# Will this change to a Trainium2 kernel pass its check?

The kernel runs 3 model parts in a row (persimmon, moonl, qwen317) on the 8 cores of one Trainium2 chip. It is written with Tile and Bass and kept as a source tree under src/, which a build step joins into one file. The check builds it, runs it in the instruction-level simulator with the race detector on, and compares the outputs with a reference. The source before the change passes.

## The change

~~~diff
--- a/src/persimmon/norm_in.py
+++ b/src/persimmon/norm_in.py
@@ -8,20 +8,21 @@
     job.touch(m.norm_cols16, m.norm_cols)
     hold(job.dve, *job.norm_cols_marks)
     job.norm_cols_ready = job.V.tick(job.dve.tensor_copy(m.norm_cols[:], m.norm_cols16[:]))
-def norm_tile(job, t, on_act=False):
-    m, dve = job.mem, job.dve
-    x = m.x[:, t, :]
-    if on_act:
-        job.touch(m.room4, m.norm_junk)
-        less, scale, ready = layer_stats_on_act(job, x, WIDTH, EPS, m.room4, m.norm_junk[:], [job.x_marks[t], job.room4_read])
-        hold(dve, ready)
-        job.room4_read = normed = job.V.tick(dve.tensor_scalar(x, x, less, scale, Op.add, Op.mult))
-        return normed
+def norm_tile(job, t):
+    m, dve, x = job.mem, job.dve, job.mem.x[:, t, :]
     job.touch(m.room)
     hold(dve, job.x_marks[t])
     mean, scale, ready = layer_stats(job, [x[:, 512 * i : 512 * i + 512] for i in range(4)], EPS, m.room)
     hold(dve, ready)
     return job.V.tick(dve.tensor_scalar(x, x, mean, scale, Op.subtract, Op.mult))
+def stats_on_act(job, t):
+    m = job.mem
+    job.touch(m.room4, m.norm_junk)
+    return layer_stats_on_act(job, m.x[:, t, :], WIDTH, EPS, m.room4, m.norm_junk[:], [job.x_marks[t]])
+def apply_stats(job, t, less, scale, ready):
+    x = job.mem.x[:, t, :]
+    hold(job.dve, ready)
+    return job.V.tick(job.dve.tensor_scalar(x, x, less, scale, Op.add, Op.mult))
 def flip_tiles(job, tiles, normed, banks, every):
     m, pe, width = job.mem, job.pe, 128 * len(tiles)
     per_bank, marks = 1024 // width, []
--- a/src/persimmon/opening.py
+++ b/src/persimmon/opening.py
@@ -4,8 +4,6 @@
 from src.persimmon.qkv import project, project_one
 from src.persimmon.rotate import Rotation, spread_rows
 from src.persimmon.rotate import tables as turn_tables
-SOON = (0, 1, 2)
-LATE = (3, 4, 5)
 class Opening:
     def __init__(self, job, vectors):
         m = self.mem = job.mem
@@ -21,11 +19,10 @@
         self.own = [plan.load_own_rows(job, half, ()) for half in range(2)]
         self.flip_banks, job.v_marks, job.qkT_marks = m.ring(6, 7), [None] * 6, [None] * 6
         self.rotation, self.sets, self.full, self.normed, self.flipped = Rotation(job), {}, {}, {}, {}
-        job.room4_read = None
     def banks(self, t):
         return self.mem.banks[t % 3], self.mem.banks[3 + t % 3]
-    def norm(self, t, on_act=False):
-        self.normed[t] = norm_in.norm_tile(self.job, t, on_act)
+    def norm(self, t):
+        self.normed[t] = norm_in.norm_tile(self.job, t)
     def turn_over(self, tiles, every):
         marks = norm_in.flip_tiles(self.job, tiles, [self.normed[t] for t in tiles], self.flip_banks, every)
         self.flipped.update(dict.fromkeys(tiles, marks))
@@ -43,34 +40,44 @@
         job, m = self.job, self.mem
         self.norm(0)
         norm_in.columns(job)
-        for t in (0, 1):
-            self.turn_over((t,), 2)
-            self.one(t, 0)
-            self.one(t, 1)
-            self.norm(t + 1)
+        self.turn_over((0,), 2)
+        self.one(0, 0)
+        spread_rows(job, self.rows.landed(), (m.banks[2], m.banks[5]))
+        turn_tables(job)
+        self.one(0, 1)
+        self.norm(1)
+        self.turn_over((1,), 2)
+        self.one(1, 0)
+        self.one(1, 1)
+        self.norm(2)
         self.one(0, 2)
         self.one(1, 2)
-        spread_rows(job, self.rows.landed(), (m.banks[2], m.banks[5]))
-        turn_tables(job)
         self.begin(0)
         self.turn_over((2,), 2)
         for which in range(3):
             self.one(2, which)
         self.norm(3)
         self.begin(1)
+        stats = norm_in.stats_on_act(job, 4)
+        self.norm(5)
         self.finish(0)
-        self.norm(5)
-        self.norm(4, on_act=True)
+        self.turn_over((3,), 2)
+        self.all(3)
         self.begin(2)
         self.finish(1)
-        self.turn_over(LATE, 4)
-        for t in LATE:
-            self.all(t)
-            self.flip(t - 3)
-            self.finish(t - 1)
-            if t < 5:
-                self.begin(t)
+        self.normed[4] = norm_in.apply_stats(job, 4, *stats)
+        self.turn_over((4, 5), 4)
+        self.flip(0)
+        self.all(4)
+        self.begin(3)
+        self.finish(2)
+        self.flip(1)
+        self.all(5)
+        self.begin(4)
+        self.finish(3)
+        self.flip(2)
         tables.vectors(job, self.vectors)
+        self.finish(4)
         self.flip(3)
         self.begin(5)
         self.flip(4)
--- a/src/schedule.py
+++ b/src/schedule.py
@@ -32,7 +32,7 @@
     m_plan.load_projections(job, [projected])
     steps = p_attention.begin(job).tiles(range(6), sender(job))
     advance(steps, 3)
-    keep(job, m.banks[7], 14)
+    keep(job, m.banks[7], 4)
     opening.close(m.banks[7])
     return opening.own, steps
 def persimmon_attention_up(job):
@@ -101,8 +101,6 @@
         projection = m_project.Projection(job)
         with job.section():
             ready = m_enter.latent(job, 0, own, flipped, m.banks[6])
-            m_plan.load_down(job, [lowered])
-            q_plan.load_keys(job, [lowered])
             m_project.turn_tables(job, m.banks[4], [lowered])
             lat = m_enter.flip_latent(job, 0, ready, m.banks[7])
         x.gather(m.latent0[:], lat[:])
@@ -124,17 +122,18 @@
         with job.section():
             advance(steps, 2)
             projection.banks, projection.swap_banks = m.ring(0, 1, 7), m.ring(4)
-            job.result([m.tokens1], [projection.queries(1)])
+            asked = projection.queries(1)
+            job.result([m.tokens1], [asked])
             projection.arrange(1)
             full = projection.keys_values(1)
-            q_plan.load_weights(job, [full])
-            q_plan.load_small(job, [full])
-    return attention, steps
+            m_plan.load_down(job, [lowered, asked])
+            q_plan.load_keys(job, [lowered, asked])
+    return attention, steps, full
 def send_y0(job, buffer, half):
     rows = getattr(job.mem, f"rows{half}")
     job.exchange.to_first(lambda r: buffer[r], rows[:])
     job.sp.dma_start(buffer[0], rows[:])
-def moonl_attention(job, attention, steps):
+def moonl_attention(job, attention, steps, projected):
     m, x = job.mem, job.exchange
     received = numbered(m, "recv", range(5))
     narrow = lambda t: t[:, : m_config.WIDTH]
@@ -168,12 +167,14 @@
         job.act.preload_act_table_set("silu_and_others")
         for half in range(2):
             with job.section():
-                if half == 0:
-                    q_prepare.tables(job)
                 full = gate_up.blocks(half, range(m_config.HIDDEN_BLOCKS))
                 job.result([getattr(m, f"tokens{half}")], [full])
                 if half:
                     q_plan.load_values(job, [full])
+                    q_prepare.tables(job)
+                else:
+                    q_plan.load_weights(job, [projected])
+                    q_plan.load_small(job, [projected])
     return gate_up, y0
 def moonl_down(job, gate_up):
     m, x = job.mem, job.exchange
@@ -222,8 +223,7 @@
     q_plan.place(job.mem)
     with job.tc.manual_schedule():
         persimmon_attention_up(job)
-        attention, steps = persimmon_down_moonl_entry(job)
-        gate_up, y0 = moonl_attention(job, attention, steps)
+        gate_up, y0 = moonl_attention(job, *persimmon_down_moonl_entry(job))
         y1 = moonl_down(job, gate_up)
         with job.tc.If(job.rank < 1):
             for half in range(2):
~~~

## Review

The diff moves spread_rows and turn_tables in src/persimmon/opening.py to before the second and third projections of tile 0. Which banks, tiles and marks do the opening's methods use, and what stands after the hunk?

~~~text
$ cat -n src/persimmon/opening.py | sed -n '1,80p'
1	from src.common import norms, tables
2	from src.common.stream import Batch
3	from src.persimmon import norm_in, plan
4	from src.persimmon.qkv import project, project_one
5	from src.persimmon.rotate import Rotation, spread_rows
6	from src.persimmon.rotate import tables as turn_tables
7	SOON = (0, 1, 2)
8	LATE = (3, 4, 5)
9	class Opening:
10	    def __init__(self, job, vectors):
11	        m = self.mem = job.mem
12	        self.job, self.vectors = job, vectors
13	        plan.load_inputs(job)
14	        tables.build(job)
15	        self.rows = Batch(job, job.act, "rows_landed")
16	        plan.load_rows(job, self.rows)
17	        job.act.preload_act_table_set("natural_log_exp_and_others")
18	        norms.constants(job)
19	        plan.load_weights(job)
20	        plan.load_bias_rows(job)
21	        self.own = [plan.load_own_rows(job, half, ()) for half in range(2)]
22	        self.flip_banks, job.v_marks, job.qkT_marks = m.ring(6, 7), [None] * 6, [None] * 6
23	        self.rotation, self.sets, self.full, self.normed, self.flipped = Rotation(job), {}, {}, {}, {}
24	        job.room4_read = None
25	    def banks(self, t):
26	        return self.mem.banks[t % 3], self.mem.banks[3 + t % 3]
27	    def norm(self, t, on_act=False):
28	        self.normed[t] = norm_in.norm_tile(self.job, t, on_act)
29	    def turn_over(self, tiles, every):
30	        marks = norm_in.flip_tiles(self.job, tiles, [self.normed[t] for t in tiles], self.flip_banks, every)
31	        self.flipped.update(dict.fromkeys(tiles, marks))
32	    def one(self, t, which):
33	        self.full[t] = project_one(self.job, t, which, self.flipped[t], self.banks(t)[which == 2])
34	    def all(self, t):
35	        self.full[t] = project(self.job, t, self.flipped[t], *self.banks(t))
36	    def begin(self, t):
37	        self.sets[t] = self.rotation.begin(t, self.full[t], *self.banks(t))
38	    def finish(self, t):
39	        self.rotation.finish(self.sets[t])
40	    def flip(self, t, bank=None):
41	        self.rotation.flip(t, self.sets[t], bank or self.flip_banks.next())
42	    def projections(self):
43	        job, m = self.job, self.mem
44	        self.norm(0)
45	        norm_in.columns(job)
46	        for t in (0, 1):
47	            self.turn_over((t,), 2)
48	            self.one(t, 0)
49	            self.one(t, 1)
50	            self.norm(t + 1)
51	        self.one(0, 2)
52	        self.one(1, 2)
53	        spread_rows(job, self.rows.landed(), (m.banks[2], m.banks[5]))
54	        turn_tables(job)
55	        self.begin(0)
56	        self.turn_over((2,), 2)
57	        for which in range(3):
58	            self.one(2, which)
59	        self.norm(3)
60	        self.begin(1)
61	        self.finish(0)
62	        self.norm(5)
63	        self.norm(4, on_act=True)
64	        self.begin(2)
65	        self.finish(1)
66	        self.turn_over(LATE, 4)
67	        for t in LATE:
68	            self.all(t)
69	            self.flip(t - 3)
70	            self.finish(t - 1)
71	            if t < 5:
72	                self.begin(t)
73	        tables.vectors(job, self.vectors)
74	        self.flip(3)
75	        self.begin(5)
76	        self.flip(4)
77	        return self.full[5]
78	    def close(self, bank):
79	        self.finish(5)
80	        self.flip(5, bank)
~~~

The opening uses banks t % 3 and 3 + t % 3 per tile and banks 6 and 7 for flips (lines 22 to 26). The diff now calls begin(3) before finish(2), where lines 67 to 72 finished first. Which tiles and waits do Rotation, spread_rows and tables, imported at lines 5 and 6, use?

~~~text
$ cat -n src/persimmon/rotate.py | sed -n '1,80p'
1	from concourse import mybir
2	from src.common.norms import inverse_root
3	from src.common.order import Ring, hold
4	from src.persimmon.config import EPS, HEAD, SCALE, TILES, TURN
5	Op, Act = mybir.AluOpType, mybir.ActivationFunctionType
6	AX = mybir.AxisListType
7	PARTS = ((slice(0, TURN), slice(TURN, 2 * TURN), -1.0), (slice(TURN, 2 * TURN), slice(0, TURN), 1.0))
8	def spread_rows(job, landed, banks):
9	    m, pe = job.mem, job.pe
10	    job.touch(m.ones, m.small_rows, m.qkv_bias, m.head_gain, *(b.pair for b in banks))
11	    job.ones_ready = job.V.tick(job.dve.memset(m.ones[:], 1.0))
12	    hold(pe, job.ones_ready, landed)
13	    pe.matmul(banks[0].f32, m.ones[:1, :], m.small_rows[:, :512], start=True, stop=True)
14	    full = job.P.tick(pe.matmul(banks[1].f32[:, :384], m.ones[:1, :], m.small_rows[:, 512:], start=True, stop=True))
15	    hold(job.dve, full)
16	    banks[0].free = job.V.tick(job.dve.tensor_copy(m.qkv_bias[:, :512], banks[0].f32))
17	    hold(job.act, full)
18	    job.act.activation(m.qkv_bias[:, 512:], banks[1].f32[:, :256], Act.Copy)
19	    gains = m.head_gain[:].rearrange("p j e -> p (j e)")
20	    banks[1].free = job.A.tick(job.act.activation(gains, banks[1].f32[:, 256:384], Act.Copy))
21	    job.spread_marks = [banks[0].free, banks[1].free, landed]
22	def tables(job):
23	    m, pool, G = job.mem, job.pool, job.G
24	    job.touch(m.turn_a, m.turn_b, m.angles, m.head_gain)
25	    hold(pool, *job.spread_marks)
26	    cos, sin = m.angles[:, 0], m.angles[:, 1]
27	    for j, scale in ((0, SCALE), (1, 1.0)):
28	        every = lambda cut: m.head_gain[:, j, cut].unsqueeze(1).broadcast_to([128, TILES, cut.stop - cut.start])
29	        rest = slice(2 * TURN, HEAD)
30	        for to, other, sign in PARTS:
31	            pool.tensor_tensor(m.turn_a[:, :, j, to], cos, every(to), Op.mult)
32	            last = G.tick(pool.tensor_tensor(m.turn_b[:, :, j, to], sin, every(other), Op.mult))
33	            hold(pool, last)
34	            last = G.tick(pool.tensor_scalar(m.turn_b[:, :, j, to], m.turn_b[:, :, j, to], sign * scale, None, Op.mult))
35	        last = G.tick(pool.tensor_copy(m.turn_a[:, :, j, rest], every(rest)))
36	        if scale != 1.0:
37	            hold(pool, last)
38	            last = G.tick(pool.tensor_scalar(m.turn_a[:, :, j, :], m.turn_a[:, :, j, :], scale, None, Op.mult))
39	    job.turn_ready = last
40	class Scratch:
41	    def __init__(self, m, i):
42	        self.qk, self.turned, self.squares = (getattr(m, f"{n}{i}") for n in ("qk", "turned", "squares"))
43	        self.crossed, self.qkr, self.sums = (getattr(m, f"{n}{i}") for n in ("crossed", "qkr", "qk_sums"))
44	        self.tensors = (self.qk, self.turned, self.squares, self.crossed, self.qkr, self.sums)
45	        self.squared = self.reduced = self.summed = self.flipped = self.ready = None
46	class Rotation:
47	    def __init__(self, job):
48	        self.job, self.sets = job, Ring([Scratch(job.mem, i) for i in range(2)])
49	    def begin(self, t, full, qk_bank, v_bank):
50	        job, m, s = self.job, self.job.mem, self.sets.next()
51	        dve, act, pool = job.dve, job.act, job.pool
52	        job.touch(m.qkv_bias, m.v, m.turn_a, m.turn_b, qk_bank.pair, v_bank.pair, *s.tensors)
53	        hold(dve, full, s.squared, s.summed, *job.spread_marks)
54	        flat = s.qk[:].rearrange("p h e -> p (h e)")
55	        qk = qk_bank.free = job.V.tick(dve.tensor_tensor(flat, qk_bank.f32, m.qkv_bias[:, :512], Op.add))
56	        hold(act, qk, s.reduced)
57	        s.squared = job.A.tick(act.activation(s.squares[:], s.qk[:], Act.Square))
58	        v_bank.free = job.V.tick(dve.tensor_tensor(m.v[:, t, :], v_bank.f32[:, :256], m.qkv_bias[:, 512:], Op.add))
59	        job.v_marks[t] = v_bank.free
60	        four = lambda ap: ap.rearrange("p (j h) e -> p j h e", j=2)
61	        spread = lambda ap: ap.unsqueeze(2).broadcast_to([128, 2, 4, ap.shape[-1]])
62	        hold(pool, qk, job.turn_ready, s.ready)
63	        turned = job.G.tick(pool.tensor_tensor(four(s.turned[:]), four(s.qk[:]), spread(m.turn_a[:, t]), Op.mult))
64	        for to, other, _ in PARTS:
65	            crossed = four(s.crossed[:, :, to])
66	            last = job.G.tick(pool.tensor_tensor(crossed, four(s.qk[:, :, other]), spread(m.turn_b[:, t, :, to]), Op.mult))
67	        hold(pool, turned, last)
68	        both = s.turned[:, :, : 2 * TURN]
69	        s.summed = job.G.tick(pool.tensor_tensor(both, both, s.crossed[:], Op.add))
70	        return s
71	    def finish(self, s):
72	        job, dve = self.job, self.job.dve
73	        sums, scale = s.sums[:, :8], s.sums[:, 8:]
74	        hold(dve, s.squared)
75	        s.reduced = job.V.tick(dve.tensor_reduce(sums, s.squares[:], AX.X, Op.add))
76	        ready = inverse_root(job, scale, sums, 1.0 / HEAD, EPS, s.reduced)
77	        hold(dve, ready, s.summed, s.flipped)
78	        out = s.qkr[:].rearrange("p (h e) -> p h e", h=8)
79	        spread = scale.unsqueeze(2).broadcast_to([128, 8, HEAD])
80	        s.ready = job.V.tick(dve.tensor_tensor(out, s.turned[:], spread, Op.mult))
~~~

Rotation has two scratch sets (line 48), so finish(t) must precede begin(t+2); the new order keeps that. spread_rows uses banks 2 and 5 and tables reads angles on Pool. Still open are room4, the early spread_rows, the moved loads and the moved q_prepare.tables. From the schedule.py hunks: what do the loads, marks and sections look like around them?

~~~text
$ cat -n src/schedule.py | sed -n '22,101p'
22	from src.qwen317 import prepare as q_prepare
23	from src.qwen317 import project as q_project
24	def numbered(m, name, numbers):
25	    return [getattr(m, f"{name}{i}") for i in numbers]
26	def sender(job):
27	    return lambda tile: getattr(job.mem, f"send{tile % 3}")
28	def persimmon_opening(job):
29	    m = job.mem
30	    opening = p_opening.Opening(job, p_plan.VECTORS + m_plan.VECTORS + q_plan.VECTORS)
31	    projected = opening.projections()
32	    m_plan.load_projections(job, [projected])
33	    steps = p_attention.begin(job).tiles(range(6), sender(job))
34	    advance(steps, 3)
35	    keep(job, m.banks[7], 14)
36	    opening.close(m.banks[7])
37	    return opening.own, steps
38	def persimmon_attention_up(job):
39	    m, x = job.mem, job.exchange
40	    received = numbered(m, "recv", range(6))
41	    with job.section():
42	        own, steps = persimmon_opening(job)
43	    with x.block([*(r[:] for r in received), m.gathered0[:], m.gathered1[:]], sends=8):
44	        for t in range(6):
45	            if t == 4:
46	                with job.section():
47	                    advance(steps, 1)
48	                    p_middle.flip_half(job, 0, normed, (m.banks[0], m.banks[1]))
49	                x.gather(m.gathered0[:], m.flipped0[:])
50	            with job.section():
51	                if t == 3:
52	                    advance(steps, 3)
53	                    normed = p_middle.norm_rows(job, 0, own[0], m.ring(0, 1, 7))
54	                _, rows, copies = finish(steps)
55	                job.result([rows], copies)
56	            x.scatter(received[t][:], rows[:])
57	        assert next(steps, None) is None
58	        up = p_mlp.Up(job)
59	        with job.section():
60	            up.blocks(0, range(0, 1))
61	            normed = p_middle.norm_rows(job, 1, own[1], m.ring(6, 7))
62	            up.blocks(0, range(1, 4))
63	            p_middle.flip_half(job, 1, normed, (m.banks[4], m.banks[5]))
64	        x.gather(m.gathered1[:], m.flipped1[:])
65	        with job.section():
66	            up.blocks(0, range(4, 8))
67	        with job.section():
68	            raised = up.blocks(1, range(8))
69	            m_plan.load_gate_up(job, [raised])
70	            m_plan.load_attention(job, [raised])
71	            m_attention.silence_copy(job)
72	    job.up_ready = up.ready
73	def own_rows(job, half):
74	    return getattr(job.mem, f"rows{half}")[: m_config.rows(half), : m_config.WIDTH]
75	def enter_moonl(job, half):
76	    m = job.mem
77	    job.tail_marks[half] = p_tail.rows_out(job, half, m.ring(6, 7))[-1:]
78	    return m_enter.norm(job, half, own_rows(job, half), job.tail_marks[half], m.entry_normed)
79	def persimmon_down_moonl_entry(job):
80	    m, x = job.mem, job.exchange
81	    received = numbered(m, "recv", range(6))
82	    gathers = [m.tokens0, m.tokens1, m.latent0, m.latent1]
83	    job.tail_marks, job.normed2_read, job.latn_read = [None, None], None, None
84	    flips = (m.banks[4], m.banks[5])
85	    with x.block([*(r[:] for r in received), *(g[:] for g in gathers)], sends=10):
86	        banks = m.ring(0, 1, 2, 3)
87	        for t in range(6):
88	            rows = sender(job)(t)
89	            with job.section():
90	                if t == 3:
91	                    m_project.widen_angles(job)
92	                if t == 4:
93	                    normed = enter_moonl(job, 0)
94	                copies, lowered = p_mlp.down(job, t, rows, banks, (job.up_ready, *job.wdn_marks))
95	                job.result([rows], copies)
96	            x.scatter(received[t][:], rows[:])
97	            if t == 4:
98	                with job.section():
99	                    own, flipped = m_enter.flip(job, 0, m.entry_normed, normed, "moonl_g_a", flips)
100	                x.gather(m.tokens0[:], own[:])
101	        projection = m_project.Projection(job)
~~~

Below line 101 the diff moves load_down, load_keys, load_weights, load_small and q_prepare.tables between sections. Which mark does each load wait on, and what stands around it in this file?

~~~text
$ cat -n src/schedule.py | sed -n '102,181p'
102	        with job.section():
103	            ready = m_enter.latent(job, 0, own, flipped, m.banks[6])
104	            m_plan.load_down(job, [lowered])
105	            q_plan.load_keys(job, [lowered])
106	            m_project.turn_tables(job, m.banks[4], [lowered])
107	            lat = m_enter.flip_latent(job, 0, ready, m.banks[7])
108	        x.gather(m.latent0[:], lat[:])
109	        with job.section():
110	            job.result([m.tokens0], [projection.queries(0)])
111	            projection.arrange(0)
112	            normed = enter_moonl(job, 1)
113	        with job.section():
114	            projection.keys_values(0)
115	            own, flipped = m_enter.flip(job, 1, m.entry_normed, normed, "moonl_g_a", flips)
116	        x.gather(m.tokens1[:], own[:])
117	        attention = m_attention.begin(job, projection.marks)
118	        steps = attention.tiles(range(5), sender(job))
119	        with job.section():
120	            ready = m_enter.latent(job, 1, own, flipped, m.banks[6])
121	            advance(steps, 4)
122	            lat = m_enter.flip_latent(job, 1, ready, m.banks[7])
123	        x.gather(m.latent1[:], lat[:])
124	        with job.section():
125	            advance(steps, 2)
126	            projection.banks, projection.swap_banks = m.ring(0, 1, 7), m.ring(4)
127	            job.result([m.tokens1], [projection.queries(1)])
128	            projection.arrange(1)
129	            full = projection.keys_values(1)
130	            q_plan.load_weights(job, [full])
131	            q_plan.load_small(job, [full])
132	    return attention, steps
133	def send_y0(job, buffer, half):
134	    rows = getattr(job.mem, f"rows{half}")
135	    job.exchange.to_first(lambda r: buffer[r], rows[:])
136	    job.sp.dma_start(buffer[0], rows[:])
137	def moonl_attention(job, attention, steps):
138	    m, x = job.mem, job.exchange
139	    received = numbered(m, "recv", range(5))
140	    narrow = lambda t: t[:, : m_config.WIDTH]
141	    y0 = [job.nc.dram_tensor(f"y0_rows{half}", [8, 48, 2048], BF16) for half in range(2)]
142	    buffers = [*(r[:] for r in received), m.tokens0[:], m.tokens1[:], *(y[:, :, :] for y in y0)]
143	    with x.block(buffers, sends=9):
144	        for t in range(5):
145	            with job.section():
146	                _, rows, copies = finish(steps)
147	                job.result([rows], copies)
148	            x.scatter(narrow(received[t]), narrow(rows))
149	            if t == 3:
150	                with job.section():
151	                    normed = m_middle.norm_rows(job, 0, m.ring(0, 1))
152	        assert next(steps, None) is None
153	        with job.section():
154	            q_prepare.clear(job, [attention.read])
155	            job.key_marks = [None] * 8
156	            q_prepare.flip_keys(job, range(8), m.ring(2, 3))
157	            own, _ = m_enter.flip(job, 0, m.middle_normed, normed, "moonl_g_m", (m.banks[4], m.banks[5]))
158	        x.gather(m.tokens0[:], own[:])
159	        with job.section():
160	            normed = m_middle.norm_rows(job, 1, m.ring(0, 1))
161	            q_prepare.flip_keys(job, range(8, 16), m.ring(2, 3))
162	        gate_up = m_mlp.GateUp(job)
163	        with job.section():
164	            own, _ = m_enter.flip(job, 1, m.middle_normed, normed, "moonl_g_m", (m.banks[4], m.banks[5]))
165	        x.gather(m.tokens1[:], own[:])
166	        for half in range(2):
167	            send_y0(job, y0[half], half)
168	        job.act.preload_act_table_set("silu_and_others")
169	        for half in range(2):
170	            with job.section():
171	                if half == 0:
172	                    q_prepare.tables(job)
173	                full = gate_up.blocks(half, range(m_config.HIDDEN_BLOCKS))
174	                job.result([getattr(m, f"tokens{half}")], [full])
175	                if half:
176	                    q_plan.load_values(job, [full])
177	    return gate_up, y0
178	def moonl_down(job, gate_up):
179	    m, x = job.mem, job.exchange
180	    received = numbered(m, "recv", range(6))
181	    narrow = lambda t: t[:, : m_config.WIDTH]
~~~

Keys still load in lines 102 to 131 before flip_keys at line 156, but which queues and bytes the moved loads use was not shown. From the calls q_plan.load_weights, load_small, load_keys and q_prepare.tables: which files define them and place their tiles?

~~~text
$ grep -rnE 'def (load_\w+|tables|turn_tables|clear|flip_keys|place|keep|layer_stats\w*|build|landed)\(|room4|norm_junk|\broom\b|"?angles\b' src
src/qwen317/plan.py:10:def place(mem):
src/qwen317/plan.py:37:def load_keys(job, after):
src/qwen317/plan.py:42:def load_values(job, after):
src/qwen317/plan.py:47:def load_weights(job, after):
src/qwen317/plan.py:56:def load_small(job, after):
src/qwen317/prepare.py:5:def flip_keys(job, sequences, banks):
src/qwen317/prepare.py:24:def tables(job):
src/qwen317/prepare.py:37:def clear(job, after):
src/moonl/project.py:6:def widen_angles(job):
src/moonl/project.py:8:    job.touch(m.angles2, m.wide_angles)
src/moonl/project.py:12:            dst = m.wide_angles[:, j, :, 32 * part : 32 * part + 32]
src/moonl/project.py:15:def turn_tables(job, bank, after):
src/moonl/project.py:17:    job.touch(m.turn2_0, m.turn2_1, m.wide_angles, m.table16, bank.pair)
src/moonl/project.py:21:            last = pe.transpose(bank.b16[:, 128 * t : 128 * t + 128], m.wide_angles[:, j, t, :], job.ident)
src/moonl/plan.py:15:def place(mem):
src/moonl/plan.py:44:    put("own_angles", (48, 2, 2, 32), BF16, 210848, (1, 7))
src/moonl/plan.py:48:    put("wide_angles", (128, 2, 5, 128), BF16, 176896, (5, 7))
src/moonl/plan.py:56:def load_projections(job, after):
src/moonl/plan.py:58:    job.touch(m.wq2, m.wkv, m.wlift, m.angles2, m.own_angles, m.odd_flag)
src/moonl/plan.py:75:            job.angle2_marks.append(load(m.own_angles[at : at + 16, half, j, :], own))
src/moonl/plan.py:78:def load_attention(job, after):
src/moonl/plan.py:83:def load_gate_up(job, after):
src/moonl/plan.py:92:def load_down(job, after):
src/moonl/enter.py:10:    room = m.room3
src/moonl/enter.py:11:    job.touch(normed, room)
src/moonl/enter.py:13:    squared = job.A.tick(job.act.activation(normed[:n, :], src, Act.Square, accum_out=room[:n, 0:1]))
src/moonl/enter.py:14:    scaled = inverse_root(job, room[:n, 1:2], room[:n, 0:1], 1.0 / WIDTH, EPS, squared)
src/moonl/enter.py:16:    return job.V.tick(job.dve.tensor_scalar(normed[:n, :], src, room[:n, 1:2], None, Op.mult))
src/moonl/enter.py:26:    lat, room, spin = m.latn, m.room3, m.lat32
src/moonl/enter.py:27:    job.touch(own, m.wkv, lat, room, spin, m.own_angles, bank.pair)
src/moonl/enter.py:33:    squared = job.A.tick(act.activation(lat[:n, :LATENT], bank.f32[:n, :LATENT], Act.Square, accum_out=room[:n, 2:3]))
src/moonl/enter.py:34:    scaled = inverse_root(job, room[:n, 3:4], room[:n, 2:3], 1.0 / LATENT, EPS, squared)
src/moonl/enter.py:36:    dve.tensor_scalar(lat[:n, :LATENT], bank.f32[:n, :LATENT], room[:n, 3:4], None, Op.mult)
src/moonl/enter.py:37:    cos, sin = m.own_angles[:n, half, 0, :], m.own_angles[:n, half, 1, :]
src/schedule.py:91:                    m_project.widen_angles(job)
src/common/warm.py:2:def keep(job, bank, n):
src/common/arena.py:19:    def place(self, name, shape, dtype, at, phases):
src/common/stream.py:20:    def landed(self):
src/common/tables.py:9:def build(job):
src/common/attend.py:7:def place(mem, prefix, at, phases):
(78 lines in all)
~~~

The list shows q_plan's place and its loads in src/qwen317/plan.py, lines 10 to 56, but not yet room4's place. Which bytes, phases and waits do load_keys, load_weights, load_small and load_values take?

~~~text
$ cat -n src/qwen317/plan.py | sed -n '8,75p'
8	}
9	VECTORS = ["qwen317_g_a"]
10	def place(mem):
11	    put = mem.place
12	    put("kcache", (128, 16, 512), BF16, 106496, (7, 11))
13	    put("wqkv3", (128, 16, 512), BF16, 57344, (8, 11))
14	    put("wo3", (128, 2, 2048), BF16, 49152, (8, 11))
15	    put("vcache", (128, 16, 4, 128), BF16, 73728, (10, 11))
16	    put("spread_q", (128, 16, 32), BF16, 98304, (9, 11))
17	    put("spread_p", (128, 4, 16, 32), BF16, 99328, (9, 11))
18	    put("gain3", (32, 2, 128), BF16, 206432, (8, 11))
19	    put("angles3", (32, 2, 64), BF16, 206944, (8, 11))
20	    put("turn3", (32, 2, 2, 128), F32, 207200, (8, 11))
21	    put("pick", (32, 2), F32, 209248, (8, 11))
22	    put("x3", (16, 2048), F32, 0, (11, 11))
23	    put("h3", (16, 2048), BF16, 8192, (11, 11))
24	    put("h3T", (128, 16, 32), BF16, 23424, (11, 11))
25	    put("qk3", (32, 2, 128), F32, 12800, (11, 11))
26	    put("v3", (32, 128), F32, 13824, (11, 11))
27	    put("turned3", (32, 2, 128), F32, 14336, (11, 11))
28	    put("crossed3", (32, 2, 128), F32, 15360, (11, 11))
29	    put("junk3", (32, 128), F32, 16384, (11, 11))
30	    put("qkr3", (32, 2, 128), BF16, 16896, (11, 11))
31	    put("stats3", (32, 16), F32, 17408, (11, 11))
32	    put("p3", (32, 512), BF16, 17472, (11, 11))
33	    put("mix3", (32, 128), F32, 18496, (11, 11))
34	    put("mixr3", (32, 128), BF16, 19008, (11, 11))
35	    put("mixT3", (128, 32), BF16, 19264, (11, 11))
36	    put("y3", (16, 2048), BF16, 19328, (11, 11))
37	def load_keys(job, after):
38	    m = job.mem
39	    job.touch(m.kcache)
40	    src = job.ins["qwen317_k_past"].rearrange("b o (p j) e -> p (b o) (j e)", j=4)
41	    job.kcache_marks = [job.stream.load(m.kcache[:, 4 * i : 4 * i + 4, :], src[:, 4 * i : 4 * i + 4], after) for i in range(4)]
42	def load_values(job, after):
43	    m = job.mem
44	    job.touch(m.vcache)
45	    src = job.ins["qwen317_v_past"].rearrange("b o (p j) e -> p (b o) j e", j=4)
46	    job.vcache_marks = [job.stream.load(m.vcache[:, 4 * i : 4 * i + 4], src[:, 4 * i : 4 * i + 4], after) for i in range(4)]
47	def load_weights(job, after):
48	    m, load = job.mem, job.stream.load
49	    job.touch(m.wqkv3, m.wo3)
50	    job.wqkv3_marks = []
51	    for n, at, width in (("q", 0, 256), ("k", 256, 128), ("v", 384, 128)):
52	        w = job.ins[f"qwen317_w_{n}"].rearrange("(k p) c -> p k c", p=128)
53	        job.wqkv3_marks.append(load(m.wqkv3[:, :, at : at + width], w, after))
54	    wo = job.ins["qwen317_w_o"].rearrange("(k p) c -> p k c", p=128)
55	    job.wo3_mark = load(m.wo3[:], wo, after)
56	def load_small(job, after):
57	    m, ins, load = job.mem, job.ins, job.stream.load
58	    job.touch(m.gain3, m.angles3, m.pick)
59	    job.small3_marks = []
60	    for j, n in enumerate(("g_qn", "g_kn")):
61	        g = ins[f"qwen317_{n}"].rearrange("(o c) -> o c", o=1).broadcast_to([32, 128])
62	        job.small3_marks.append(load(m.gain3[:, j, :], g, after))
63	    for j, n in enumerate(("cos", "sin")):
64	        job.small3_marks.append(load(m.angles3[:, j, :], ins[f"qwen317_{n}"].broadcast_to([32, 64]), after))
65	    pick = job.nc.inline_tensor((np.arange(32)[:, None] % 2 == np.arange(2)[None, :]).astype(np.float32), name="pick")
66	    job.small3_marks.append(load(m.pick[:], pick[:, :], after))
~~~

After the placement of the Qwen tiles at lines 10 to 36 of src/qwen317/plan.py, the other tenants decide overlaps. From place in src/moonl/plan.py:15 and the put form at its lines 44 and 48: which tiles of this plan lie at which bytes in which phases?

~~~text
$ grep -rnE '^\s+(put|mem\.place|attend\.place|place)\(|room4|norm_junk' src/moonl/plan.py
17:    put("tokens0", (128, 8, 12, 48), BF16, 0, (5, 9))
18:    put("tokens1", (128, 8, 12, 32), BF16, 9216, (5, 9))
19:    put("latent0", (128, 8, 4, 48), BF16, 15360, (5, 7))
20:    put("latent1", (128, 8, 4, 32), BF16, 18432, (5, 7))
21:    put("v2", (128, 5, 256), BF16, 20480, (7, 8))
22:    put("krT", (128, 5, 128), BF16, 23040, (7, 8))
23:    put("wq2", (128, 12, 384), BF16, 49152, (1, 7))
24:    put("wkv", (128, 12, 448), BF16, 58368, (1, 7))
25:    put("wlift", (128, 3, 512), BF16, 69120, (1, 7))
26:    put("wgu", (128, 12, 1024), BF16, 73728, (5, 9))
27:    put("wo2", (128, 2, 1536), BF16, 98304, (5, 8))
28:    put("wdn2", (128, 4, 1536), BF16, 139264, (7, 10))
29:    put("qnT", (128, 2, 5, 128), BF16, 151552, (7, 8))
30:    put("knT", (128, 2, 5, 128), BF16, 154112, (7, 8))
31:    put("hid2T", (128, 4, 5, 128), BF16, 151552, (9, 10))
32:    put("res20", (48, 1536), F32, 156672, (8, 11))
33:    put("res21", (32, 1536), F32, 164864, (8, 11))
34:    attend.place(mem, "m_", 173056, (8, 8))
35:    put("own0", (128, 12, 48), BF16, 193536, (5, 10))
36:    put("ownlat0", (128, 4, 48), BF16, 194688, (5, 10))
37:    put("own1", (128, 12, 32), BF16, 195072, (5, 10))
38:    put("ownlat1", (128, 4, 32), BF16, 195840, (5, 10))
39:    put("entry_normed", (48, 1536), BF16, 156672, (6, 7))
40:    put("middle_normed", (48, 1536), BF16, 130048, (8, 10))
41:    put("lat32", (48, 128), F32, 104448, (5, 7))
42:    put("latn", (48, 512), BF16, 104960, (5, 7))
43:    put("room3", (128, 8), F32, 210816, (5, 11))
44:    put("own_angles", (48, 2, 2, 32), BF16, 210848, (1, 7))
45:    put("angles2", (128, 2, 5, 32), BF16, 211104, (1, 7))
46:    put("odd_flag", (128, 1), F32, 211744, (0, 8))
47:    put("qrT", (128, 5, 128), BF16, 122880, (7, 8))
48:    put("wide_angles", (128, 2, 5, 128), BF16, 176896, (5, 7))
49:    put("latp", (128, 3, 5, 128), BF16, 173056, (7, 7))
50:    put("qt", (128, 384), F32, 135424, (7, 7))
51:    put("qx", (128, 384), F32, 136960, (7, 7))
52:    put("qraw", (128, 384), BF16, 138496, (7, 7))
54:        put(f"turn2_{i}", (128, 5, 128), F32, 124160 + 2560 * i, (7, 7))
55:        put(f"silu{i}", (128, 384), F32, 134144 + 1536 * i, (9, 9))
~~~

From the persimmon hunks: room, norm_junk, room4 and angles have placements the earlier list cut off. Which bytes and phases does src/persimmon/plan.py give to room4, norm_junk, the scratch sets, turn_a and turn_b?

~~~text
$ cat -n src/persimmon/plan.py | sed -n '1,80p'
1	import concourse.bass as bass
2	from src.common import attend
3	from src.common.arena import BF16, F32
4	EIGHT = ("core_a", "core_b", "hbm")
5	SHARDS = {
6	    **{f"persimmon_w_{n}": (None, EIGHT) for n in ("q", "k", "v", "up")},
7	    **{f"persimmon_b_{n}": (EIGHT,) for n in ("q", "k", "v", "up")},
8	    **{f"persimmon_w_{n}": (EIGHT, None) for n in ("o", "down")},
9	}
10	VECTORS = [f"persimmon_{n}" for n in ("g_m", "b_m", "b_up")]
11	def place(mem):
12	    put = mem.place
13	    put("x", (128, 6, 2048), BF16, 0, (0, 0))
14	    put("gathered0", (128, 8, 16, 48), BF16, 0, (1, 4))
15	    put("gathered1", (128, 8, 16, 48), BF16, 12288, (1, 4))
16	    put("hT", (128, 16, 768), BF16, 24576, (0, 0))
17	    for i in range(6):
18	        put(f"recv{i}", (128, 2048), BF16, 24576 + 4096 * i, (1, 11))
19	    put("wqkv", (128, 3, 16, 256), BF16, 49152, (0, 0))
20	    put("wup", (128, 16, 1024), BF16, 73728, (0, 4))
21	    put("wdn", (128, 8, 2048), BF16, 106496, (0, 6))
22	    put("wo", (128, 2, 2048), BF16, 139264, (0, 2))
23	    put("qkT", (128, 4, 768), BF16, 147456, (0, 2))
24	    put("v", (128, 6, 256), BF16, 153600, (0, 2))
25	    put("hidT", (128, 8, 6, 128), BF16, 139264, (3, 6))
26	    for i in range(2):
27	        put(f"qk{i}", (128, 8, 64), F32, 156672 + 2048 * i, (0, 0))
28	        put(f"turned{i}", (128, 8, 64), F32, 160768 + 2048 * i, (0, 0))
29	        put(f"squares{i}", (128, 8, 64), F32, 164864 + 2048 * i, (0, 0))
30	        put(f"crossed{i}", (128, 8, 32), F32, 168960 + 1024 * i, (0, 0))
31	        put(f"qkr{i}", (128, 512), BF16, 171008 + 1024 * i, (0, 0))
32	        put(f"qk_sums{i}", (128, 16), F32, 192256 + 64 * i, (0, 0))
33	    put("turn_a", (128, 6, 2, 64), F32, 186112, (0, 0))
34	    put("turn_b", (128, 6, 2, 32), F32, 189184, (0, 0))
35	    put("angles", (128, 2, 6, 16), BF16, 177792, (0, 0))
36	    put("head_gain", (128, 2, 64), F32, 183744, (0, 0))
37	    put("small_rows", (1, 896), BF16, 184256, (0, 0))
38	    put("norm_cols16", (128, 2, 16), BF16, 179968, (0, 0))
39	    put("norm_cols", (128, 2, 16), F32, 180032, (0, 0))
40	    put("qkv_bias", (128, 768), BF16, 190720, (0, 0))
41	    put("norm_junk", (128, 2048), BF16, 173056, (0, 0))
42	    put("room4", (128, 4), F32, 177152, (0, 0))
43	    put("table32", (128, 560), F32, 181248, (0, 0))
44	    put("vec_rows", (128, 128), BF16, 183488, (0, 0))
45	    put("res0", (48, 2048), F32, 156672, (1, 5))
46	    put("res1", (48, 2048), F32, 164864, (1, 7))
47	    for i in range(2):
48	        put(f"relu{i}", (128, 384), F32, 151552 + 1536 * i, (3, 4))
49	    attend.place(mem, "p_", 173056, (1, 2))
50	    for i in range(3):
51	        put(f"send{i}", (128, 2048), BF16, 181248 + 4096 * i, (1, 11))
52	    put("flipped0", (128, 16, 48), BF16, 193536, (1, 4))
53	    put("flipped1", (128, 16, 48), BF16, 195072, (1, 4))
54	    put("rows0", (48, 2048), BF16, 196608, (1, 11))
55	    put("rows1", (48, 2048), BF16, 200704, (1, 11))
56	    put("table16", (128, 560), BF16, 204800, (0, 11))
57	    put("vec_cols", (128, 128), F32, 205920, (0, 11))
58	    put("bias_rows", (33, 2048), BF16, 206432, (0, 7))
59	    put("ones", (33, 128), BF16, 211776, (0, 7))
60	    put("room", (128, 32), F32, 210528, (0, 11))
61	    put("room2", (128, 32), F32, 210656, (0, 11))
62	    put("eps", (128, 2), F32, 210784, (0, 11))
63	def load_inputs(job):
64	    m, ins, load = job.mem, job.ins, job.stream.load
65	    job.touch(m.wqkv, m.angles, m.norm_cols16)
66	    x = ins["persimmon_x"]
67	    tile = lambda t: load(m.x[:, t, :], x[128 * t : 128 * t + 128, :])
68	    job.x_marks = [tile(0)]
69	    cols = [load(m.norm_cols16[:, j, :], ins[f"persimmon_{n}"].rearrange("(p k) -> p k", k=16)) for j, n in enumerate(("g_a", "b_a"))]
70	    job.norm_cols_marks, job.wqkv_marks = cols, []
71	    for j, n in enumerate("qkv"):
72	        w = ins[f"persimmon_w_{n}"].rearrange("(p k) c -> p k c", k=16)
73	        job.wqkv_marks.append([load(m.wqkv[:, j, ks, :], w[:, ks, :]) for ks in (slice(0, 8), slice(8, 16))])
74	        job.x_marks.append(tile(j + 1))
75	    job.x_marks += [tile(t) for t in range(4, 6)]
76	def load_rows(job, batch):
77	    m, ins, at = job.mem, job.ins, 0
78	    job.touch(m.small_rows, m.angles)
79	    for n in ("b_q", "b_k", "b_v", "g_qn", "g_kn"):
80	        src = ins[f"persimmon_{n}"].rearrange("(o c) -> o c", o=1)
~~~

Placement showed room4 at 177152 beside norm_junk ending there, both disjoint from angles at 177792; kcache ends at 122880 where qrT begins. Tiles do not overlap there. Rotation's sets are reused every second tile (rotate.py:48), so flip(t) must precede finish(t+2). Which waits and flipped mark does flip, called in opening.py:41, set?

~~~text
$ cat -n src/persimmon/rotate.py | sed -n '71,100p'
71	    def finish(self, s):
72	        job, dve = self.job, self.job.dve
73	        sums, scale = s.sums[:, :8], s.sums[:, 8:]
74	        hold(dve, s.squared)
75	        s.reduced = job.V.tick(dve.tensor_reduce(sums, s.squares[:], AX.X, Op.add))
76	        ready = inverse_root(job, scale, sums, 1.0 / HEAD, EPS, s.reduced)
77	        hold(dve, ready, s.summed, s.flipped)
78	        out = s.qkr[:].rearrange("p (h e) -> p h e", h=8)
79	        spread = scale.unsqueeze(2).broadcast_to([128, 8, HEAD])
80	        s.ready = job.V.tick(dve.tensor_tensor(out, s.turned[:], spread, Op.mult))
81	    def flip(self, t, s, bank):
82	        job, m, pe = self.job, self.job.mem, self.job.pe
83	        job.touch(m.qkT, m.table16, bank.pair, s.qkr)
84	        hold(pe, s.ready, bank.free)
85	        for j in range(4):
86	            last = pe.transpose(bank.b16[:, 128 * j : 128 * j + 128], s.qkr[:, 128 * j : 128 * j + 128], job.ident)
87	        s.flipped = job.P.tick(last)
88	        hold(job.act, s.flipped)
89	        src = bank.b16[:, :512].rearrange("p (j i) -> p j i", j=4)
90	        bank.free = job.A.tick(job.act.activation(m.qkT[:, :, 128 * t : 128 * t + 128], src, Act.Copy))
91	        job.qkT_marks[t] = bank.free
~~~

flip sets s.flipped at rotate.py:87 and finish waits on it at line 77; the new order runs flip(0) before finish(2), flip(1) before finish(3), flip(2) before finish(4) and flip(3) before finish(5), so that hazard closes. Next, turn_over now passes (3,) and (4, 5): from flip_tiles in the first diff hunk, how do widths, bank waits and marks depend on tiles and every?

~~~text
$ cat -n src/persimmon/norm_in.py | sed -n '1,60p'
1	from concourse import mybir
2	from src.common.norms import layer_stats, layer_stats_on_act
3	from src.common.order import hold
4	from src.persimmon.config import BLOCKS, EPS, WIDTH
5	Op, Act = mybir.AluOpType, mybir.ActivationFunctionType
6	def columns(job):
7	    m = job.mem
8	    job.touch(m.norm_cols16, m.norm_cols)
9	    hold(job.dve, *job.norm_cols_marks)
10	    job.norm_cols_ready = job.V.tick(job.dve.tensor_copy(m.norm_cols[:], m.norm_cols16[:]))
11	def norm_tile(job, t, on_act=False):
12	    m, dve = job.mem, job.dve
13	    x = m.x[:, t, :]
14	    if on_act:
15	        job.touch(m.room4, m.norm_junk)
16	        less, scale, ready = layer_stats_on_act(job, x, WIDTH, EPS, m.room4, m.norm_junk[:], [job.x_marks[t], job.room4_read])
17	        hold(dve, ready)
18	        job.room4_read = normed = job.V.tick(dve.tensor_scalar(x, x, less, scale, Op.add, Op.mult))
19	        return normed
20	    job.touch(m.room)
21	    hold(dve, job.x_marks[t])
22	    mean, scale, ready = layer_stats(job, [x[:, 512 * i : 512 * i + 512] for i in range(4)], EPS, m.room)
23	    hold(dve, ready)
24	    return job.V.tick(dve.tensor_scalar(x, x, mean, scale, Op.subtract, Op.mult))
25	def flip_tiles(job, tiles, normed, banks, every):
26	    m, pe, width = job.mem, job.pe, 128 * len(tiles)
27	    per_bank, marks = 1024 // width, []
28	    job.touch(m.table16, m.norm_cols)
29	    hold(pe, job.tables_ready, *normed)
30	    for first in range(0, BLOCKS, per_bank):
31	        bank, ks = banks.next(), range(first, min(first + per_bank, BLOCKS))
32	        job.touch(bank.pair)
33	        hold(pe, bank.free)
34	        for k in ks:
35	            for j, t in enumerate(tiles):
36	                at = width * (k - first) + 128 * j
37	                src = m.x[:, t, :].rearrange("p (c k) -> p k c", k=BLOCKS)[:, k, :]
38	                last = pe.transpose(bank.b16[:, at : at + 128], src, job.ident)
39	        full = job.P.tick(last)
40	        on_dve = first // per_bank % every == every - 1
41	        hold(job.dve if on_dve else job.act, full, job.norm_cols_ready)
42	        for k in ks:
43	            out = m.hT[:, k, 128 * tiles[0] : 128 * tiles[0] + width]
44	            src = bank.b16[:, width * (k - first) : width * (k - first) + width]
45	            gain, bias = m.norm_cols[:, 0, k : k + 1], m.norm_cols[:, 1, k : k + 1]
46	            if on_dve:
47	                bank.free = job.V.tick(job.dve.tensor_scalar(out, src, gain, bias, Op.mult, Op.add))
48	            else:
49	                bank.free = job.A.tick(job.act.activation(out, src, Act.Identity, bias=bias, scale=gain))
50	            marks.append(bank.free)
51	    return marks
~~~

flip_tiles holds PE on each tile's normed mark and on bank.free, and gives one mark per block k (lines 29 to 51), so splitting LATE keeps those waits. Next, the moved loads go through job.stream.load (src/qwen317/plan.py:41 to 66). From the Stream file listed for landed: which semaphores, lanes and engines do load and landed use?

~~~text
$ cat -n src/common/stream.py | sed -n '1,70p'
1	from src.common.order import Mark, hold
2	class Stream:
3	    def __init__(self, job, depth):
4	        self.job, self.depth, self.count = job, depth, 0
5	        self.sems = [job.tc.alloc_semaphore(f"load{i}") for i in range(depth)]
6	    def load(self, dst, src, after=()):
7	        sp, lap, sem = self.job.sp, self.count // self.depth, self.sems[self.count % self.depth]
8	        if lap:
9	            sp.wait_ge(sem, 16 * lap)
10	        hold(sp, *after)
11	        sp.dma_start(dst, src).then_inc(sem, 16)
12	        self.count += 1
13	        return Mark(sem, 16 * lap + 16)
14	class Batch:
15	    def __init__(self, job, engine, name):
16	        self.engine, self.sem, self.count = engine, job.tc.alloc_semaphore(name), 0
17	    def load(self, dst, src):
18	        self.engine.dma_start(dst, src).then_inc(self.sem, 16)
19	        self.count += 1
20	    def landed(self):
21	        return Mark(self.sem, 16 * self.count)
~~~

Stream.load issues on SP with a wait on the lane's semaphore from its second lap on, so marks stay monotonic. From the moved loads and tables: who waits on kcache_marks, small3_marks, wqkv3_marks, wo3_mark and turn3?

~~~text
$ grep -rnE 'small3_marks|turn3\b|turn3_ready|kcache_marks|wqkv3_marks|wo3_mark|wdn2_marks|def touch|def section|accum_out|def layer_stats|return less|return .*scale, |q_prepare\.tables' src
src/qwen317/project.py:8:    job.touch(m.h3T, m.wqkv3, m.qk3, m.v3, m.turned3, m.crossed3, m.junk3, m.qkr3, m.stats3, m.turn3, m.pick, bank.pair)
src/qwen317/project.py:9:    hold(pe, job.h3_ready, bank.free, *job.wqkv3_marks)
src/qwen317/project.py:15:    hold(dve, full, *job.small3_marks)
src/qwen317/project.py:23:        squared = job.A.tick(act.activation(m.junk3[:], x, Act.Square, accum_out=m.stats3[:, 2 + j : 3 + j]))
src/qwen317/project.py:26:    hold(dve, bank.free, job.turn3_ready)
src/qwen317/project.py:27:    dve.tensor_tensor(m.turned3[:], m.qk3[:], m.turn3[:, 0], Op.mult)
src/qwen317/project.py:28:    dve.tensor_tensor(m.crossed3[:, :, :64], m.qk3[:, :, 64:], m.turn3[:, 1, :, :64], Op.mult)
src/qwen317/project.py:29:    last = V.tick(dve.tensor_tensor(m.crossed3[:, :, 64:], m.qk3[:, :, :64], m.turn3[:, 1, :, 64:], Op.mult))
src/qwen317/plan.py:20:    put("turn3", (32, 2, 2, 128), F32, 207200, (8, 11))
src/qwen317/plan.py:41:    job.kcache_marks = [job.stream.load(m.kcache[:, 4 * i : 4 * i + 4, :], src[:, 4 * i : 4 * i + 4], after) for i in range(4)]
src/qwen317/plan.py:50:    job.wqkv3_marks = []
src/qwen317/plan.py:53:        job.wqkv3_marks.append(load(m.wqkv3[:, :, at : at + width], w, after))
src/qwen317/plan.py:55:    job.wo3_mark = load(m.wo3[:], wo, after)
src/qwen317/plan.py:59:    job.small3_marks = []
src/qwen317/plan.py:62:        job.small3_marks.append(load(m.gain3[:, j, :], g, after))
src/qwen317/plan.py:64:        job.small3_marks.append(load(m.angles3[:, j, :], ins[f"qwen317_{n}"].broadcast_to([32, 64]), after))
src/qwen317/plan.py:66:    job.small3_marks.append(load(m.pick[:], pick[:, :], after))
src/qwen317/enter.py:24:    squared = job.A.tick(act.activation(m.h3[:], m.x3[:], Act.Square, accum_out=m.stats3[:n, 0:1]))
src/qwen317/finish.py:10:    copies, _ = partial_sums(job, banks, rows, GROUP, weights, WIDTH, out, (mixed, job.wo3_mark), SEQUENCES)
src/qwen317/prepare.py:11:        hold(pe, bank.free, job.kcache_marks[pair // 2])
src/qwen317/prepare.py:26:    job.touch(m.gain3, m.angles3, m.turn3)
src/qwen317/prepare.py:27:    hold(pool, *job.small3_marks)
src/qwen317/prepare.py:31:            a, b = m.turn3[:, 0, j, to], m.turn3[:, 1, j, to]
src/qwen317/prepare.py:36:            job.turn3_ready = G.tick(pool.tensor_scalar(b, b, sign, None, Op.mult))
src/qwen317/attend.py:34:    bank.free = job.A.tick(act.activation(m.p3[:], bank.f32[:ROWS, :], Act.Exp, bias=s(8), accum_out=s(9)))
src/moonl/mlp.py:41:    return partial_sums(job, banks, rows, HIDDEN_BLOCKS, weights, WIDTH, out, (wait, *job.wdn2_marks))
src/moonl/plan.py:96:    job.wdn2_marks = [job.stream.load(m.wdn2[:, 2 * i : 2 * i + 2, :], w[:, 2 * i : 2 * i + 2, :], after) for i in range(2)]
src/moonl/enter.py:13:    squared = job.A.tick(job.act.activation(normed[:n, :], src, Act.Square, accum_out=room[:n, 0:1]))
src/moonl/enter.py:33:    squared = job.A.tick(act.activation(lat[:n, :LATENT], bank.f32[:n, :LATENT], Act.Square, accum_out=room[:n, 2:3]))
src/schedule.py:172:                    q_prepare.tables(job)
src/common/job.py:19:    def section(self):
src/common/job.py:27:    def touch(self, *tensors):
src/common/attend.py:76:        u.exped = job.A.tick(job.act.activation(u.p, s, Act.Exp, bias=top, accum_out=u.total))
src/common/norms.py:16:def layer_stats(job, parts, eps, room):
src/common/norms.py:23:def layer_stats_on_act(job, x, n, eps, room, junk, arrived):
src/common/norms.py:26:    last = A.tick(act.activation(junk, x, Act.Identity, accum_out=room[:, 0:1]))
src/common/norms.py:30:    last = A.tick(act.activation(junk, x, Act.Square, bias=room[:, 1:2], accum_out=room[:, 2:3]))
src/persimmon/norm_in.py:24:    return job.V.tick(dve.tensor_scalar(x, x, mean, scale, Op.subtract, Op.mult))
src/persimmon/middle.py:23:    return job.V.tick(dve.tensor_scalar(rows[:], res[:], mean, scale, Op.subtract, Op.mult))
~~~

The last grep showed Pool waiting on small3_marks at prepare.py:27, PE on kcache_marks at prepare.py:11 and DVE on turn3_ready at project.py:26; it did not show the bodies of touch, section or layer_stats_on_act. No hazard that was read fires. Does the changed kernel pass its check?

## Verdict

1. The change reorders the opening, splits the ACT statistics of tile 4 from their DVE use, lowers keep's count and moves loads and q_prepare.tables.
2. Scratch sets (rotate.py:48) alternate. The new order still has finish(t) before begin(t+2), and flip(t) before finish(t+2), so s.ready and s.flipped (lines 77, 80, 84, 87) belong to the right tile.
3. Early spread_rows uses banks 2 and 5, while tiles 0 and 1 project into 0, 3, 1 and 4 (opening.py:26). Pool's tables waits on landed through spread_marks (rotate.py:21, 25).
4. flip_tiles waits on every normed mark and on bank.free, and returns one mark per block (norm_in.py:29-51). Widths 128 and 256 fit per_bank.
5. room4 (177152) is apart from norm_junk and room. apply_stats waits on ready; tile 4 is its one user in the opening, so dropping room4_read likely costs nothing.
6. load_down and load_keys keep lowered and add asked. load_weights keeps the mark full under the name projected. Each precedes its waiters: prepare.py:11, mlp.py:41, project.py:9. Stream lanes stay ordered (stream.py:8-11).
7. tables on Pool follows load_small and waits on small3_marks (prepare.py:27); DVE waits on turn3_ready (project.py:26).
8. The risk that weighs most is SP blocking on asked. Its mark is emitted before the loads, so likely no cycle. The bodies of keep, touch, section and layer_stats_on_act were not read and stay open, weighed as low.

Forecast: passes.

## The check

~~~text
tile_stack_persimmon_moonl_qwen317.py: 39 modules, 1853 lines
Relative error of output 0 in the simulator: 3.855e-03
Relative error of output 1 in the simulator: 5.333e-03
Relative error of output 2 in the simulator: 5.064e-03
1 passed
~~~

## What the pass rests on

The changed kernel passed. The change moves spread_rows ahead of most PE and ACT work of tiles 0 and 1, so its wait on landed at rotate.py:12 seems to carry the new order. Which other lines of src/ wait on landed or touch small_rows?

~~~text
$ grep -rnE 'landed|small_rows|spread_marks|load_rows|rows_landed' src
src/common/stream.py:20:    def landed(self):
src/common/tables.py:18:    batch = Batch(job, job.act, "tables_landed")
src/common/tables.py:20:    hold(job.dve, batch.landed())
src/common/tables.py:32:    batch = Batch(job, job.sp, "vectors_landed")
src/common/tables.py:38:    job.vec_first, job.vec_count, job.vec_landed = first, at, batch.landed()
src/common/tables.py:42:    hold(job.pe, job.tables_ready, job.vec_landed, bank.free)
src/persimmon/opening.py:13:        self.rows = Batch(job, job.act, "rows_landed")
src/persimmon/opening.py:14:        plan.load_rows(job, self.rows)
src/persimmon/opening.py:45:        spread_rows(job, self.rows.landed(), (m.banks[2], m.banks[5]))
src/persimmon/plan.py:37:    put("small_rows", (1, 896), BF16, 184256, (0, 0))
src/persimmon/plan.py:76:def load_rows(job, batch):
src/persimmon/plan.py:78:    job.touch(m.small_rows, m.angles)
src/persimmon/plan.py:81:        batch.load(m.small_rows[:, at : at + src.shape[1]], src)
src/persimmon/rotate.py:8:def spread_rows(job, landed, banks):
src/persimmon/rotate.py:10:    job.touch(m.ones, m.small_rows, m.qkv_bias, m.head_gain, *(b.pair for b in banks))
src/persimmon/rotate.py:12:    hold(pe, job.ones_ready, landed)
src/persimmon/rotate.py:13:    pe.matmul(banks[0].f32, m.ones[:1, :], m.small_rows[:, :512], start=True, stop=True)
src/persimmon/rotate.py:14:    full = job.P.tick(pe.matmul(banks[1].f32[:, :384], m.ones[:1, :], m.small_rows[:, 512:], start=True, stop=True))
src/persimmon/rotate.py:21:    job.spread_marks = [banks[0].free, banks[1].free, landed]
src/persimmon/rotate.py:25:    hold(pool, *job.spread_marks)
src/persimmon/rotate.py:53:        hold(dve, full, s.squared, s.summed, *job.spread_marks)
~~~

From load_rows at src/persimmon/plan.py:76, whose end the earlier lines cut off: which tiles does the batch fill, and does any other mark order them before the matmuls of rotate.py:13 and 14?

~~~text
$ cat -n src/persimmon/plan.py | sed -n '76,116p'
76	def load_rows(job, batch):
77	    m, ins, at = job.mem, job.ins, 0
78	    job.touch(m.small_rows, m.angles)
79	    for n in ("b_q", "b_k", "b_v", "g_qn", "g_kn"):
80	        src = ins[f"persimmon_{n}"].rearrange("(o c) -> o c", o=1)
81	        batch.load(m.small_rows[:, at : at + src.shape[1]], src)
82	        at += src.shape[1]
83	    for j, n in enumerate(("cos", "sin")):
84	        batch.load(m.angles[:, j], ins[f"persimmon_{n}"].rearrange("(t p) c -> p t c", p=128))
85	def load_weights(job):
86	    m, ins, load = job.mem, job.ins, job.stream.load
87	    job.touch(m.wo, m.wup, m.wdn)
88	    wo = ins["persimmon_w_o"].rearrange("(k p) c -> p k c", p=128)
89	    job.wo_marks = [load(m.wo[:, k, :], wo[:, k, :]) for k in range(2)]
90	    wup = ins["persimmon_w_up"].rearrange("(k p) c -> p k c", p=128)
91	    job.wup_marks = [load(m.wup[:, 4 * k : 4 * k + 4, :], wup[:, 4 * k : 4 * k + 4, :]) for k in range(4)]
92	    wdn = ins["persimmon_w_down"].rearrange("(k p) c -> p k c", p=128)
93	    job.wdn_marks = [load(m.wdn[:, 2 * k : 2 * k + 2, :], wdn[:, 2 * k : 2 * k + 2, :]) for k in range(4)]
94	def load_own_rows(job, half, after):
95	    rows, x = getattr(job.mem, f"rows{half}"), job.ins["persimmon_x"]
96	    job.touch(rows)
97	    marks = []
98	    for j in range(3):
99	        row = job.rank * 16 + 128 * (3 * half + j)
100	        marks.append(job.stream.load(rows[16 * j : 16 * j + 16, :], x[bass.ds(row, 16), :], after))
101	    return marks
102	def load_bias_rows(job):
103	    job.touch(job.mem.bias_rows)
104	    job.bias_row_marks = []
105	    for row, n in ((0, "b_o"), (32, "b_down")):
106	        b = job.ins[f"persimmon_{n}"].rearrange("(o c) -> o c", o=1)
107	        job.bias_row_marks.append(job.stream.load(job.mem.bias_rows[row : row + 1, :], b))
~~~

The grep over src/ gave the readers of rows_landed: PE at rotate.py:12, and Pool and DVE through spread_marks. load_rows fills small_rows by DMA on that batch alone (plan.py:79 to 84). Does the kernel still pass when PE no longer waits on landed?

In rotate.py:12 PE waits on landed before the matmuls of lines 13 and 14 read small_rows. The change moves spread_rows up to just after the first projection of tile 0, so less work lies between the row loads and these reads. No other wait on rows_landed precedes them: Pool and DVE wait through spread_marks only later. Without landed, nothing that was read orders the DMA writes of small_rows before the PE reads, so the race detector should report a data race, or the read should find unwritten bytes.

~~~diff
--- a/src/persimmon/rotate.py
+++ b/src/persimmon/rotate.py
@@ -9,7 +9,7 @@
     m, pe = job.mem, job.pe
     job.touch(m.ones, m.small_rows, m.qkv_bias, m.head_gain, *(b.pair for b in banks))
     job.ones_ready = job.V.tick(job.dve.memset(m.ones[:], 1.0))
-    hold(pe, job.ones_ready, landed)
+    hold(pe, job.ones_ready)
     pe.matmul(banks[0].f32, m.ones[:1, :], m.small_rows[:, :512], start=True, stop=True)
     full = job.P.tick(pe.matmul(banks[1].f32[:, :384], m.ones[:1, :], m.small_rows[:, 512:], start=True, stop=True))
     hold(job.dve, full)
~~~

The check should fail with a data race between the DMA writes of small_rows and the PE matmul at rotate.py:13 or 14; an uninitialized read of small_rows is the less likely outcome.

~~~text
tile_stack_persimmon_moonl_qwen317.py: 39 modules, 1853 lines
E   concourse.bass_interp.WorkerRaceCondition: Worker process crashed during simulation: 1 (exit code 1), 2 (exit code 1), 3 (exit code 1), 4 (exit code 1), 5 (exit code 1), 6 (exit code 1), 7 (exit code 1), 8 (exit code 1)
E   Worker 1 raised bass_rust.RaceCondition: Single-core race (core 0)
E   READ(timed_kernel/small_rows_129) without proper synchronization with prior op WRITE(timed_kernel/small_rows_129) that updates rows_landed to 16, but this READ only waited on rows_landed >= 0. The prior op is SDMA packets on HWDGE queue of Activation (qActDynamicHW) engines 0 (#1 on engine 0).
E   Prior Instruction I-257 : ACT DMACopy out=[dt.bfloat16@timed_kernel/small_rows_129_set:[[896, 1], [1, 256]]] in=[dt.bfloat16@persimmon_b_q_set:[[256, 1], [1, 256]]] queue=qActDynamicHW mode=Copy oob_is_err=True cce_op=AluOpType.bypass single_packet=False ant_dge_precooked=True  update:S[rows_landed]+=16 layer=timed_kernel
E   Current Instruction I-394 :  PE Matmult wait:S[dve_count]>=19 out=[dt.float32@pair1_set:[[1024, 128], [1, 512]]] in=[dt.bfloat16@timed_kernel/small_rows_129_set:[[896, 1], [1, 512]], dt.bfloat16@timed_kernel/ones_158_set:[[128, 1], [1, 128]]] start_tensor_calc=True stop_tensor_calc=True tile_size=(32, 128) tile_position=(0, 0)  layer=timed_kernel
E   Prior WRITE AP: PhysicalAccessPattern(ap=[[896, 1], [1, 256]], offset=0, dtype=dt.bfloat16, dynamic_ap_info=None, memref='timed_kernel/small_rows_129', memsetref='timed_kernel/small_rows_129_set', shape_register=None, bass_ap=None)
E   Current READ AP: PhysicalAccessPattern(ap=[[896, 1], [1, 512]], offset=0, dtype=dt.bfloat16, dynamic_ap_info=None, memref='timed_kernel/small_rows_129', memsetref='timed_kernel/small_rows_129_set', shape_register=None, bass_ap=None)
E   Shadow view of prior WRITE:5
E   Shadow view of current READ:138
E   Prior Instruction Traceback:
E     File "test_sim_stack_persimmon_moonl_qwen317.py", line 1161, in test_tile_stack_persimmon_moonl_qwen317
E       _rtest()
E     File "test_sim_stack_persimmon_moonl_qwen317.py", line 867, in test_tile_stack_persimmon_moonl_qwen317
E       _ret = tile_stack_persimmon_moonl_qwen317_kernel(tc, ins, outs)
E     File "src/main.py:9, in tile_stack_persimmon_moonl_qwen317_kernel
E       schedule__run(common_job__Job(tc, ins, outs))
E     File "src/schedule.py:225, in schedule__run
E       schedule__persimmon_attention_up(job)
E     File "src/schedule.py:42, in schedule__persimmon_attention_up
E       own, steps = schedule__persimmon_opening(job)
E     File "src/schedule.py:30, in schedule__persimmon_opening
E       opening = persimmon_opening__Opening(job, persimmon_plan__VECTORS + moonl_plan__VECTORS + qwen317_plan__VECTORS)
E     File "src/persimmon/opening.py:14, in __init__
E       persimmon_plan__load_rows(job, self.rows)
E     File "src/persimmon/plan.py:81, in persimmon_plan__load_rows
E       batch.load(m.small_rows[:, at : at + src.shape[1]], src)
E     File "src/common/stream.py:18, in load
E       self.engine.dma_start(dst, src).then_inc(self.sem, 16)
E   Current Instruction Traceback:
E     File "test_sim_stack_persimmon_moonl_qwen317.py", line 1161, in test_tile_stack_persimmon_moonl_qwen317
E       _rtest()
E     File "test_sim_stack_persimmon_moonl_qwen317.py", line 867, in test_tile_stack_persimmon_moonl_qwen317
E       _ret = tile_stack_persimmon_moonl_qwen317_kernel(tc, ins, outs)
E     File "src/main.py:9, in tile_stack_persimmon_moonl_qwen317_kernel
E       schedule__run(common_job__Job(tc, ins, outs))
E     File "src/schedule.py:225, in schedule__run
E       schedule__persimmon_attention_up(job)
E     File "src/schedule.py:42, in schedule__persimmon_attention_up
E       own, steps = schedule__persimmon_opening(job)
E     File "src/schedule.py:31, in schedule__persimmon_opening
...
E     File "src/persimmon/rotate.py:13, in persimmon_rotate__spread_rows
E       pe.matmul(banks[0].f32, m.ones[:1, :], m.small_rows[:, :512], start=True, stop=True)
E   caused by RuntimeError: in instruction I-394: OpDebugInfo(OpDebugInfoData { op_name: None, tensorizer_id: None, filename: Some("tile_stack_persimmon_moonl_qwen317.py"), lineno: Some(983), bass_funcname: Some("persimmon_rotate__spread_rows"), kernel_name: Some("test_tile_stack_persimmon_moonl_qwen317:timed_kernel"), 
E   (The other workers' errors are in this exception's `raised`, and on stderr.)
1 failed
~~~

## Why

In the changed kernel `spread_rows` stands right after `one(0, 0)` in src/persimmon/opening.py, and its matmuls read `small_rows` behind the PE hold on `landed` at src/persimmon/rotate.py:12, a hold the diff leaves as it was. `rows_landed` counts the DMAs on the Activation queue that fill `small_rows` and `angles`. That version passed. With `landed` alone taken out of the hold, worker 1 raised a RaceCondition: the matmul at line 13 had waited on `rows_landed` >= 0, while the prior write updates it to 16. The runs isolate this wait at the new place only; the old place without it and the other parts of the diff were not tried one by one. To carry away: in these runs the PE read of `small_rows` held behind the wait on `rows_landed` and raced without it.

Read before the verdict: src/persimmon/opening.py:1-80, src/persimmon/rotate.py:1-80, src/schedule.py:22-101, src/schedule.py:102-181, src/qwen317/plan.py:8-75, src/persimmon/plan.py:1-80, src/persimmon/rotate.py:71-100, src/persimmon/norm_in.py:1-60, src/common/stream.py:1-70.
